# Will this change to a Trainium2 kernel pass its check?

The kernel runs 3 model parts in a row (tinystar, lstm, stablelm) on the 8 cores of one Trainium2 chip. It is written with Tile and Bass and kept as a source tree under src/, which a build step joins into one file. The check builds it, runs it in the instruction-level simulator with the race detector on, and compares the outputs with a reference. The source before the change passes.

## The change

~~~diff
--- a/src/common/plan.py
+++ b/src/common/plan.py
@@ -1,7 +1,7 @@
 SBUF_BYTES = 192 * 1024
 BANK_BYTES = 2048
 SLOT = 9216
-SLOTS = 7
+SLOTS = 8
 SPOTS = {}
 def _lay(first, table, limit=SBUF_BYTES):
     for name, size in table:
@@ -42,7 +42,6 @@
     ("hid", 6144),
     ("rows", 9728),
     ("wkv", 1536),
-    ("keys_raw", 12288),
 ])
 _share("const_raw", "hid")
 _share("kv", "mixed")
@@ -63,15 +62,14 @@
     ("scores", 2048),
     ("top", 256),
     ("spread_max", 512),
-], SPOTS["keys_raw"][0])
+])
 _share("y0", "sx")
 _share("x_raw", "query_blocks")
 _share("y2_mine", "v_new")
 _share("smix", "spread_max")
-SPOTS["smix_all"] = (SPOTS["keys_raw"][0], 4096)
-SPOTS["y2"] = (SPOTS["keys_raw"][0] + 4096, 4096)
-LATE_WEIGHTS = {"w_in": 0, "w_back": 8192, "lstm_o": 16384, "so": 18432, "sq": 26624, "sk": 34816, "sv": 43008}
-_lay(_ring + 51200, [
+LATE_WEIGHTS = {"sk": 0, "sv": 8192, "w_in": 36864, "w_back": 45056, "lstm_o": 53248, "so": 55296, "sq": 63488}
+_gap = _ring + 16384
+_lay(_gap, [
     ("sxn", 2048),
     ("sh", 4096),
     ("qk", 2048),
@@ -79,17 +77,21 @@
     ("product", 1024),
     ("sq", 512),
     ("angles_cast", 64),
-], _keys)
-_lay(_ring + 51200, [
+], _gap + 20480)
+_lay(_gap, [
     ("shifted", 2048),
     ("weight_blocks", 4096),
     ("new_diagonal", 1024),
     ("srec", 2048),
     ("smix_half", 2048),
     ("sx_mine", 512),
-], _keys)
+    ("smix_all", 4096),
+    ("y2", 4096),
+], _gap + 20480)
 def values_spot(group):
-    return ("ring", LATE_WEIGHTS["sq"] + 4096 * group) if group < 6 else ("keys", 4096 * (group - 6))
+    if group < 6:
+        return "ring", 4096 * group if group < 4 else LATE_WEIGHTS["sq"] + 4096 * (group - 4)
+    return "keys", 4096 * (group - 6)
 BANKS = {
     "wide": (0, 2, 2),
     "queries": (0, 1, 2),
--- a/src/loads.py
+++ b/src/loads.py
@@ -12,12 +12,12 @@
     kv1, q1, o1, up1, down1 = tinystar.loads(ins, 1)
     return [
         kv0, q0,
-        Gate("kv0"), o0, up0[0], keys[0], up0[1], keys[1], up0[2], keys[2], up0[3], *down0[:2], kv1, keys[3], keys[4],
-        *down0[2:], keys[5], q1, o1, up1[0],
-        Gate("kv1"), keys[6], *up1[1:3], keys[7], up1[3], keys[8], keys[9], *down1[:2], keys[10], down1[2], keys[11],
-        down1[3], w_in, w_back, lstm_o, keys[12],
-        Gate("xt"), keys[13], keys[14],
-        Gate("state0"), keys[15], sq,
-        Gate("state1"), sk, sv, so, *values,
+        Gate("kv0"), o0, *up0[:2], *keys[0:2], *up0[2:], down0[0], keys[2], down0[1], kv1, keys[3], down0[2], keys[4],
+        down0[3], q1, keys[5], o1, keys[6], *up1[:2],
+        Gate("kv1"), *keys[7:9], *up1[2:], *keys[9:11], *down1[:2], keys[11], down1[2], *keys[12:16], down1[3],
+        w_in, w_back, lstm_o, so, sq,
+        Gate("xt"), sk,
+        Gate("state0"), sv,
+        Gate("state1"), *values,
     ]
 
--- a/src/stablelm/cache.py
+++ b/src/stablelm/cache.py
@@ -2,14 +2,13 @@
 from src.common.stream import Load
 from src.common.types import BF16, P
 from src.stablelm.config import GROUP_SEQS, GROUPS, SEQS
-RAW = 3
 def group(cache, g):
     view = cache[:, :, :, :].rearrange("b h (sh sl) e -> (h sh) b (sl e)", sl=4)
     return view[:, g * GROUP_SEQS : (g + 1) * GROUP_SEQS, :]
 def flat(tile):
     return tile[:].rearrange("p b a n -> p b (a n)")
 def key_load(ins, g):
-    return Load(f"keys{g}", [P, GROUP_SEQS, 2, P], [(flat, group(ins["stablelm_k_past"], g))], "keys_raw", 4096 * (g % RAW))
+    return Load(f"keys{g}", [P, GROUP_SEQS, 2, P], [(flat, group(ins["stablelm_k_past"], g))], "keys", 4096 * g)
 def value_load(ins, g):
     return Load(f"values{g}", [P, GROUP_SEQS, 2, P], [(flat, group(ins["stablelm_v_past"], g))], *values_spot(g))
 class Keys:
@@ -17,14 +16,13 @@
         self.core, self.tiles, self.role = core, [], role
     def turn(self, engines="VS"):
         core, nc, g = self.core, self.core.nc, len(self.tiles)
-        raw = core.stream.get(f"keys{g}", ahead=1)
-        tile = core.arena.tile("keys", [P, GROUP_SEQS, 2, P], BF16, at=4096 * g, name=f"keys{g}")
+        tile = core.stream.get(f"keys{g}", ahead=1)
         self.tiles.append(tile)
         for half in range(2):
             bank = core.arena.bank(self.role, [P, 4, 2, P], BF16, turn=half, name=f"keys_bank{g}{half}")
             for b in range(4):
                 for a in range(2):
-                    nc.tensor.transpose(bank[:, b, a, :], raw[:, 4 * half + b, a, :], core.consts.eye[:])
+                    nc.tensor.transpose(bank[:, b, a, :], tile[:, 4 * half + b, a, :], core.consts.eye[:])
             copy = nc.vector.tensor_copy if engines[half] == "V" else nc.scalar.copy
             copy(tile[:, 4 * half : 4 * half + 4, :, :], bank[:])
             yield 0.6
~~~

## Review

The change moves keys in place, drops keys_raw, adds a ring slot and reorders loads. First question: which files does src/ hold, so that the plan, stream and stage code can be opened?

~~~text
$ wc -l src/*
    1 src/NAME
  206 src/build.py
   24 src/common/arena.py
   46 src/common/consts.py
   20 src/common/core.py
   33 src/common/exchange.py
    6 src/common/matmul.py
   14 src/common/norm.py
    7 src/common/order.py
  105 src/common/plan.py
   53 src/common/stream.py
   15 src/common/tasks.py
   20 src/common/transpose.py
    9 src/common/types.py
   33 src/common/vectors.py
   22 src/loads.py
    4 src/lstm/config.py
   34 src/lstm/layer.py
   40 src/lstm/output.py
   26 src/lstm/state.py
   50 src/lstm/step.py
   19 src/lstm/weights.py
   19 src/main.py
   48 src/schedule.py
   95 src/stablelm/attend.py
   37 src/stablelm/cache.py
   12 src/stablelm/config.py
   26 src/stablelm/layer.py
   22 src/stablelm/output.py
   76 src/stablelm/project.py
   23 src/stablelm/weights.py
  111 src/tinystar/attend.py
   14 src/tinystar/config.py
   31 src/tinystar/handover.py
   47 src/tinystar/layer.py
   45 src/tinystar/project.py
   32 src/tinystar/residual.py
   26 src/tinystar/weights.py
 1451 total
~~~

The listing showed src/common/plan.py with 105 lines and src/common/stream.py with 53. This read asks how plan.py places the regions, what _keys and _ring are, and which names share the bytes of keys_raw.

~~~text
$ cat -n src/common/plan.py | sed -n '1,80p'
1	SBUF_BYTES = 192 * 1024
2	BANK_BYTES = 2048
3	SLOT = 9216
4	SLOTS = 7
5	SPOTS = {}
6	def _lay(first, table, limit=SBUF_BYTES):
7	    for name, size in table:
8	        assert name not in SPOTS and first % 32 == 0, name
9	        SPOTS[name] = (first, size)
10	        first += size
11	    assert first <= limit, f"{table[-1][0]} ends at {first}, {first - limit} bytes too far"
12	    return first
13	def _share(name, owner):
14	    SPOTS[name] = SPOTS[owner]
15	_ring = _lay(0, [
16	    ("fixed", 32),
17	    ("consts", 2688),
18	    ("gains", 384),
19	    ("stable_gains", 128),
20	    ("angles", 32),
21	    ("rows_late", 2816),
22	    ("small", 1024),
23	    ("state", 3072),
24	    ("cell", 768),
25	    ("state_mine", 384),
26	    ("h0", 2048),
27	    ("c0", 256),
28	])
29	_keys = _lay(_ring, [("ring", SLOT * SLOTS)])
30	_work = _lay(_keys, [("keys", 65536)])
31	_lay(_work, [
32	    ("kt", 4096),
33	    ("vo", 2048),
34	    ("qt", 3072),
35	    ("x", 3072),
36	    ("xn", 1536),
37	    ("h", 1536),
38	    ("kv_all", 2048),
39	    ("pt", 3072),
40	    ("mix", 1536),
41	    ("mixed", 768),
42	    ("hid", 6144),
43	    ("rows", 9728),
44	    ("wkv", 1536),
45	    ("keys_raw", 12288),
46	])
47	_share("const_raw", "hid")
48	_share("kv", "mixed")
49	_share("x_first", "mix")
50	_share("gains_rows", "x")
51	_share("stable_gains_rows", "pt")
52	_share("y0t", "hid")
53	_late = _lay(_work, [
54	    ("xt", 9216),
55	    ("x_mine", 1536),
56	    ("step", 3456),
57	    ("y1_mine", 2048),
58	    ("y1", 4096),
59	    ("outputs", 12288),
60	    ("sx", 2048),
61	    ("query_blocks", 2048),
62	    ("v_new", 512),
63	    ("scores", 2048),
64	    ("top", 256),
65	    ("spread_max", 512),
66	], SPOTS["keys_raw"][0])
67	_share("y0", "sx")
68	_share("x_raw", "query_blocks")
69	_share("y2_mine", "v_new")
70	_share("smix", "spread_max")
71	SPOTS["smix_all"] = (SPOTS["keys_raw"][0], 4096)
72	SPOTS["y2"] = (SPOTS["keys_raw"][0] + 4096, 4096)
73	LATE_WEIGHTS = {"w_in": 0, "w_back": 8192, "lstm_o": 16384, "so": 18432, "sq": 26624, "sk": 34816, "sv": 43008}
74	_lay(_ring + 51200, [
75	    ("sxn", 2048),
76	    ("sh", 4096),
77	    ("qk", 2048),
78	    ("turning", 1024),
79	    ("product", 1024),
80	    ("sq", 512),
~~~

This read asks how stream.py issues loads, assigns ring slots, handles gates and which engine queue carries each load.

~~~text
$ cat -n src/common/stream.py | sed -n '1,53p'
1	from src.common.order import SYNC
2	from src.common.plan import SLOT, SLOTS
3	from src.common.types import BF16
4	SEMAPHORES = 12
5	RUN, SHORT_RUN = 1536, 256
6	class Load:
7	    def __init__(self, name, shape, parts, spot=None, at=0, run=RUN):
8	        self.name, self.shape, self.parts, self.spot, self.at, self.run = name, shape, parts, spot, at, run
9	class Gate:
10	    def __init__(self, name):
11	        self.name = name
12	class Stream:
13	    def __init__(self, core, items):
14	        self.core, self.items, self.next, self.slot, self.count = core, list(items), 0, 0, 0
15	        self.landed = [core.tc.alloc_semaphore(f"landed{i}") for i in range(SEMAPHORES)]
16	        self.tiles, self.marks, self.gate = {}, {}, None
17	    def open(self, name, mark):
18	        self.marks[name] = mark
19	    def start(self, name):
20	        while name not in self.tiles:
21	            self._step()
22	    def run_ahead(self, count):
23	        for _ in range(count):
24	            if self.next == len(self.items) or (isinstance(self.items[self.next], Gate) and self.items[self.next].name not in self.marks):
25	                return
26	            self._step()
27	    def get(self, name, ahead=4):
28	        self.start(name)
29	        self.run_ahead(ahead)
30	        return self.tiles[name]
31	    def _step(self):
32	        item, core = self.items[self.next], self.core
33	        self.next += 1
34	        if isinstance(item, Gate):
35	            self.gate = self.marks[item.name]
36	            return
37	        if item.spot is None:
38	            spot, at = "ring", self.slot % SLOTS * SLOT
39	            self.slot += 1
40	        else:
41	            spot, at = item.spot, item.at
42	        tile = core.arena.tile(spot, item.shape, BF16, at=at, name=f"w_{item.name}")
43	        landed = self.landed[self.count % SEMAPHORES]
44	        self.count += 1
45	        done = {(landed, 16 * len(item.parts)): [tile[:]]}
46	        with core.tc.tile_critical(name=f"load_{item.name}", done=done) as section:
47	            for pick, source in item.parts:
48	                core.nc.sync.dma_start(out=pick(tile), in_=source, max_dma_last_dim=item.run).then_inc(landed, 16)
49	        if self.gate is not None:
50	            core.tc.add_manual_dep(section, self.gate.ins.name, SYNC, reason="bulk loads wait for the exchange")
51	        self.tiles[item.name] = tile
52	def whole(tile):
53	    return tile[:]
~~~

The listing showed src/tinystar/layer.py. This read asks how the layer of tinystar turns the keys, and where those turns stand among its stages.

~~~text
$ cat -n src/tinystar/layer.py | sed -n '1,47p'
1	from concourse import bass
2	from src.common.types import BF16, F32, P
3	from src.tinystar.attend import Attention
4	from src.tinystar.config import HEAD, HEADS, LAYERS, TOKENS, WIDTH
5	from src.tinystar.project import keys_and_values, normed, queries
6	from src.tinystar.residual import attention_output, feed_forward
7	def load_tokens(core, ins):
8	    raw = core.arena.tile("x_first", [P, WIDTH], BF16, name="x_first")
9	    rows = ins["tinystar_x"].rearrange("(m c) d -> c m d", c=8)
10	    core.nc.sync.dma_start(out=raw[:], in_=rows[bass.ds(core.pid, 1), :, :].squeeze(0))
11	    return raw
12	def padded(core):
13	    arena, nc = core.arena, core.nc
14	    qt = arena.tile("qt", [P, TOKENS * HEADS], BF16, name="qt")
15	    kt = [arena.tile("kt", [P, 8, P], BF16, at=2048 * v, name=f"kt{v}") for v in range(2)]
16	    core.vo = arena.tile("vo", [P, 8, P], BF16, name="vo")
17	    nc.gpsimd.memset(qt[HEAD:P, :], 0.0)
18	    for v in range(2):
19	        nc.gpsimd.memset(kt[v][HEAD:P, :, :], 0.0)
20	    nc.gpsimd.memset(kt[1][HEAD : HEAD + 3, :, :], 1.0)
21	    nc.gpsimd.memset(core.vo[:, :, HEAD : HEAD + 1], 1.0)
22	    return qt, kt
23	def run(core, x, turn_keys):
24	    raw, x = x, core.arena.tile("x", [P, WIDTH], F32, name="x")
25	    for i in range(LAYERS):
26	        h = normed(core, x if i else raw, i, "g_a", "b_a", f"a{i}")
27	        if i == 0:
28	            core.nc.scalar.copy(x[:], raw[:])
29	            qt, kt = padded(core)
30	        every = keys_and_values(core, i, h)
31	        queries(core, i, h, qt)
32	        attention = Attention(core, i, qt, kt)
33	        if i == 0:
34	            core.consts.cast("step", "spread", "split")
35	            core.stable_gains.turn("turn_keys")
36	            core.warm(6, "total")
37	        else:
38	            turn_keys(1, "VS")
39	            core.warm(4, "total")
40	        attention.take(every)
41	        mix = attention.run()
42	        attention_output(core, i, x, mix)
43	        turn_keys(2, "SS")
44	        h = normed(core, x, i, "g_m", "b_m", f"m{i}")
45	        feed_forward(core, i, x, h, lambda: turn_keys(1, "VV"), 1 + i)
46	        turn_keys(2, "SS")
47	    return x
~~~

stream.py lines 38 to 48 showed ring slots turning modulo SLOTS for loads without a spot, with the DMA on nc.sync. This read asks which loads tinystar/weights.py builds, with their parts and spots.

~~~text
$ cat -n src/tinystar/weights.py | sed -n '1,26p'
1	from src.common.stream import Gate, Load, whole
2	from src.common.types import P
3	from src.tinystar.config import HEAD, HIDDEN, KT, LAYERS, WIDTH
4	CHUNKS = HIDDEN // WIDTH
5	def spread(ap):
6	    return ap.rearrange("(p k) n -> p k n", p=P)
7	def loads(ins, i):
8	    w = {k: ins[f"tinystar_w_{k}"][i] for k in ("q", "k", "v", "o", "up", "down")}
9	    kv = Load(f"kv{i}", [P, KT, 2 * HEAD], [
10	        (lambda t: t[:, :, 0:HEAD], spread(w["k"])),
11	        (lambda t: t[:, :, HEAD : 2 * HEAD], spread(w["v"])),
12	    ], spot="wkv")
13	    q = Load(f"q{i}", [P, KT, WIDTH], [(whole, spread(w["q"]))])
14	    o = Load(f"o{i}", [P, KT, WIDTH], [(whole, w["o"].rearrange("(k p) n -> p k n", p=P))])
15	    ups, downs = [], []
16	    for j in range(CHUNKS):
17	        cut = slice(j * WIDTH, (j + 1) * WIDTH)
18	        ups.append(Load(f"up{i}{j}", [P, KT, WIDTH], [(whole, spread(w["up"][:, cut]))]))
19	        downs.append(Load(f"down{i}{j}", [P, KT, WIDTH], [(whole, spread(w["down"][cut, :]))]))
20	    return kv, q, o, ups, downs
21	def column_vectors(ins):
22	    up = ins["tinystar_b_up"][:, :].rearrange("l (u n) -> (l u) n", u=CHUNKS)
23	    return [(k, ins[f"tinystar_{k}"][:, :]) for k in ("g_a", "b_a", "g_m", "b_m")] + [("b_up", up)]
24	def row_vectors(ins):
25	    flat = lambda k: ins[f"tinystar_{k}"][:, :].rearrange("l n -> (l n)").unsqueeze(0)
26	    return [(k, flat(k)) for k in ("b_k", "b_v", "b_q", "b_o", "b_down")]
~~~

The listing showed src/stablelm/attend.py. This read asks which tiles attend.py takes, in which order, and where the gap tiles and the values are read.

~~~text
$ cat -n src/stablelm/attend.py | sed -n '1,80p'
1	from src.common.types import ACT, ALU, BF16, F32, P, X
2	from src.stablelm.config import GROUP_SEQS, HEAD, HEADS, SCALE, SEQS
3	CHUNK = 32
4	def quadrant(ap, h):
5	    return ap[32 * h : 32 * (h + 1)]
6	def scores(core, keys, queries):
7	    arena, nc = core.arena, core.nc
8	    out = arena.tile("scores", [P, SEQS, 4], F32, name="scores")
9	    for first in range(0, SEQS, CHUNK):
10	        bank = arena.bank("late", [P, CHUNK, 2, 2, HEADS], F32, turn=first // CHUNK, name=f"scores{first}")
11	        for b in range(first, first + CHUNK):
12	            for a in range(2):
13	                moving = queries[:, b, :, :, :].rearrange("p s i j -> p (s i j)")
14	                stationary = keys.tiles[b // GROUP_SEQS][:, b % GROUP_SEQS, a, :]
15	                target = bank[:, b - first, a, :, :].rearrange("p s h -> p (s h)")
16	                nc.tensor.matmul(target, stationary, moving, start=True, stop=True)
17	            if b % 16 == 15:
18	                yield 0.9
19	        for h in range(HEADS):
20	            source = quadrant(bank[:], h)[:, :, :, :, h].rearrange("p b a s -> p b (a s)")
21	            (nc.scalar.copy if h % 2 else nc.vector.tensor_copy)(quadrant(out[:, first : first + CHUNK, :], h), source)
22	    return out
23	def maxima(core, s, new):
24	    arena, nc, eye = core.arena, core.nc, core.consts.eye
25	    top = arena.tile("top", [P, SEQS], BF16, name="top")
26	    nc.vector.tensor_reduce(top[:], s[:], X, ALU.max)
27	    turned = arena.bank("odd", [P, HEADS, 32], BF16, name="top_turned")
28	    nc.tensor.transpose(turned[:].rearrange("b h s -> b (h s)"), top[:], eye[:])
29	    most = arena.tile("small", [P, HEADS], F32, at=448, name="most")
30	    nc.vector.tensor_reduce(most[:], turned[:], X, ALU.max)
31	    negative = arena.tile("small", [P, HEADS], BF16, at=480, name="negative")
32	    nc.vector.tensor_tensor(most[:], most[:], new[:], ALU.max)
33	    nc.vector.tensor_scalar(negative[:], most[:], -1.0, None, ALU.mult)
34	    wide = arena.tile("top", [P, HEADS, 32], BF16, name="top_wide")
35	    nc.vector.tensor_copy(wide[:], negative[:].unsqueeze(2).to_broadcast([P, HEADS, 32]))
36	    back = arena.bank("late", [P, SEQS], BF16, name="top_back")
37	    nc.tensor.transpose(back[:], wide[:].rearrange("b h s -> b (h s)"), eye[:])
38	    spread = arena.tile("spread_max", [P, SEQS], F32, name="spread_max")
39	    nc.vector.tensor_copy(spread[:], back[:])
40	    return negative, spread
41	def cleared_weights(core):
42	    out = core.arena.tile("weight_blocks", [P, SEQS, 4, HEADS], BF16, name="weight_blocks")
43	    core.nc.gpsimd.memset(out[:], 0.0)
44	    return out
45	def cache_weights(core, s, spread, out):
46	    arena, nc = core.arena, core.nc
47	    shifted = arena.tile("shifted", [P, SEQS, 4], F32, name="shifted")
48	    for part in (slice(0, 64), slice(64, 128)):
49	        top = spread[:, part].unsqueeze(2).to_broadcast([P, 64, 4])
50	        nc.vector.tensor_tensor(shifted[:, part, :], s[:, part, :], top, ALU.add)
51	        for h in range(HEADS):
52	            nc.scalar.activation(quadrant(out[:, part, :, h], h), quadrant(shifted[:, part, :], h), ACT.Exp, scale=SCALE)
53	def new_weights(core, new, negative):
54	    arena, nc = core.arena, core.nc
55	    shifted = arena.tile("small", [P, HEADS], F32, at=512, name="new_shifted")
56	    nc.vector.tensor_tensor(shifted[:], new[:], negative[:], ALU.add)
57	    weight = arena.tile("small", [P, HEADS], F32, at=544, name="new_weight")
58	    nc.scalar.activation(weight[:], shifted[:], ACT.Exp, scale=SCALE)
59	    out = arena.tile("new_diagonal", [P, SEQS, HEADS], BF16, name="new_diagonal")
60	    shape = [P, SEQS, HEADS]
61	    eye, weight = core.consts.eye[:].unsqueeze(2).to_broadcast(shape), weight[:].unsqueeze(1).to_broadcast(shape)
62	    nc.vector.tensor_tensor(out[:], eye, weight, ALU.mult)
63	    return out
64	def mixed(core, weights, diagonal, v_new):
65	    arena, nc = core.arena, core.nc
66	    mm = lambda *args, **flags: nc.tensor.matmul(*args, skip_group_check=True, **flags)
67	    total = arena.bank("odd", [P, SEQS, HEADS], F32, name="stotal")
68	    ones = core.consts.ones[:]
69	    for q in range(4):
70	        nc.tensor.matmul(total[:], ones, weights[:, :, q, :], start=q == 0, stop=False)
71	    nc.tensor.matmul(total[:], ones, diagonal[:], start=False, stop=True)
72	    rec = arena.tile("srec", [HEAD, SEQS, HEADS], F32, name="srec")
73	    nc.vector.reciprocal(rec[:], total[0:HEAD, :, :])
74	    out = arena.tile("smix", [P, 2, SEQS], BF16, name="smix_sb")
75	    for half in range(2):
76	        part = slice(64 * half, 64 * (half + 1))
77	        mix = arena.bank("late", [P, 64, 2, HEADS], F32, turn=half, name=f"smix{half}")
78	        for b in range(64 * half, 64 * (half + 1)):
79	            tile = core.stream.get(f"values{b // GROUP_SEQS}", ahead=1)
80	            for a in range(2):
~~~

plan.py places sxn, sh, qk and the rest of that table in the gap. This read asks which loads stablelm/project.py fetches and which gap tiles it writes.

~~~text
$ cat -n src/stablelm/project.py | sed -n '1,76p'
1	from src.common.matmul import accumulate
2	from src.common.norm import normalize
3	from src.common.types import ACT, ALU, BF16, F32, P, X
4	from src.stablelm.config import BLOCKS, EPS, HEAD, HEADS, MINE, ROTARY, SEQS, UNIQUE
5	def take_rows(core, first, second):
6	    x = core.arena.tile("sx", [P, UNIQUE], BF16, name="sx")
7	    core.nc.gpsimd.tensor_copy(x[0:96, :], first[:].rearrange("s r u -> s (r u)"))
8	    core.nc.vector.tensor_copy(x[96:P, :], second[0:32, :, :].rearrange("s r u -> s (r u)"))
9	    return x
10	def normed(core, x):
11	    arena, nc = core.arena, core.nc
12	    xn = arena.tile("sxn", [P, UNIQUE], BF16, name="sxn")
13	    normalize(core, xn[:], x[:], UNIQUE, EPS, "s", chunk=512)
14	    h = arena.tile("sh", [P, 2, BLOCKS, SEQS], BF16, name="sh")
15	    view = xn[:].rearrange("t (p k) -> t k p", k=BLOCKS)
16	    banks = [arena.bank("late", [P, BLOCKS // 2, SEQS], BF16, turn=j, name=f"sh_bank{j}") for j in range(2)]
17	    for k in range(BLOCKS):
18	        nc.tensor.transpose(banks[k // 4][:, k % 4, :], view[:, k, :], core.consts.eye[:])
19	    for k in range(BLOCKS // 2):
20	        for a in range(2):
21	            for j in (k, k + 4):
22	                source, out = banks[j // 4][:, j % 4, :], h[:, a, j, :]
23	                gain, bias = core.stable_gains.at("g", a, j), core.stable_gains.at("b", a, j)
24	                if j < 4:
25	                    nc.vector.tensor_scalar(out, source, gain, bias, ALU.mult, ALU.add)
26	                else:
27	                    nc.scalar.activation(out, source, ACT.Identity, bias=bias, scale=gain)
28	    return h
29	def queries_keys_values(core, h):
30	    bank = core.arena.bank("qkv", [P, 3, MINE], F32, name="sqkv_bank")
31	    ones = core.consts.ones[0:1, 0:SEQS]
32	    for i, name in enumerate(("q", "k", "v")):
33	        w = core.stream.get(f"s{name}")
34	        pairs = [(h[:, a, k, :], w[:, BLOCKS * a + k, :]) for a in range(2) for k in range(BLOCKS)]
35	        accumulate(core.nc, bank[:, i, :], pairs + [(ones, core.rows_late.at(f"s_b_{name}", 0, MINE))])
36	        yield 2.1
37	    return bank
38	def rotated(core, bank, angles):
39	    arena, nc = core.arena, core.nc
40	    qk = arena.tile("qk", [P, 2 * HEADS, HEAD], F32, name="qk")
41	    source = bank[:, 0:2, :].rearrange("b i (h e) -> b (i h) e", e=HEAD)
42	    nc.scalar.copy(qk[:, :, 2 * ROTARY :], source[:, :, 2 * ROTARY :])
43	    shape = [P, 2 * HEADS, ROTARY]
44	    cos, sin = (angles[:, i, :].unsqueeze(1).to_broadcast(shape) for i in range(2))
45	    lo, hi = source[:, :, 0:ROTARY], source[:, :, ROTARY : 2 * ROTARY]
46	    part = lambda i: arena.tile("turning", shape, F32, at=256 * i, name=f"turning{i}")
47	    a, b, c, d = (part(i) for i in range(4))
48	    nc.vector.tensor_tensor(a[:], lo, cos, ALU.mult)
49	    nc.vector.tensor_tensor(b[:], hi, sin, ALU.mult)
50	    nc.vector.tensor_tensor(c[:], hi, cos, ALU.mult)
51	    nc.vector.tensor_tensor(d[:], lo, sin, ALU.mult)
52	    nc.vector.tensor_tensor(qk[:, :, 0:ROTARY], a[:], b[:], ALU.subtract)
53	    nc.vector.tensor_tensor(qk[:, :, ROTARY : 2 * ROTARY], c[:], d[:], ALU.add)
54	    return qk
55	def new_scores(core, qk):
56	    arena, nc = core.arena, core.nc
57	    product = arena.tile("product", [P, HEADS, HEAD], F32, name="product")
58	    nc.vector.tensor_tensor(product[:], qk[:, 0:HEADS, :], qk[:, HEADS:, :], ALU.mult)
59	    out = arena.tile("small", [P, HEADS], F32, at=384, name="new_scores")
60	    nc.vector.tensor_reduce(out[:], product[:], X, ALU.add)
61	    return out
62	def turned_queries(core, qk):
63	    arena, nc = core.arena, core.nc
64	    out = arena.tile("query_blocks", [P, SEQS, 2, 2, 2], BF16, name="query_blocks")
65	    nc.gpsimd.memset(out[:], 0.0)
66	    q = arena.tile("sq", [P, MINE], BF16, name="sq")
67	    nc.vector.tensor_copy(q[:].rearrange("b (h e) -> b h e", e=HEAD), qk[:, 0:HEADS, :])
68	    bank = arena.bank("odd", [P, 2, SEQS], BF16, name="sq_bank")
69	    for i in range(2):
70	        nc.tensor.transpose(bank[:, i, :], q[:, i * P : (i + 1) * P], core.consts.eye[:])
71	    for half in range(2):
72	        for par in range(2):
73	            target = out[half * HEAD : (half + 1) * HEAD, :, half, :, par].rearrange("e b i -> e i b")
74	            source = bank[par * HEAD : (par + 1) * HEAD, :, :]
75	            (nc.vector.tensor_copy if par else nc.scalar.copy)(target, source)
76	    return out
~~~

cache.py fetches keys with ahead=1, and project.py line 33 fetches sq, sk and sv in that order, each running ahead by four. This read asks how residual.py fetches up and down, since that moves the stream pointer.

~~~text
$ cat -n src/tinystar/residual.py | sed -n '1,32p'
1	from src.common.matmul import accumulate, columns
2	from src.common.types import ACT, ALU, BF16, F32, P
3	from src.tinystar.config import HIDDEN, KT, PAIRS, TOKENS, WIDTH
4	PER_BANK = 3
5	def add_projected(core, x, lhs, rhs, n, bias, tag):
6	    nc, ones = core.nc, core.consts.ones[0:1, 0:TOKENS]
7	    for turn, (lo, hi) in enumerate(columns(WIDTH, WIDTH // 2)):
8	        bank = core.arena.bank("queries", [P, WIDTH // 2], F32, turn=turn, name=f"{tag}_bank{turn}")
9	        accumulate(nc, bank[:], [(lhs(k), rhs(k, lo, hi)) for k in range(n)] + [(ones, bias(lo, hi))])
10	        nc.vector.tensor_tensor(x[:, lo:hi], x[:, lo:hi], bank[:], ALU.add)
11	def attention_output(core, i, x, mix):
12	    w = core.stream.get(f"o{i}")
13	    bias = lambda lo, hi: core.rows.at("b_o", WIDTH * i + lo, hi - lo)
14	    add_projected(core, x, lambda k: mix[:, k, :], lambda k, lo, hi: w[:, k, lo:hi], PAIRS, bias, f"o{i}")
15	def feed_forward(core, i, x, h, spare, times):
16	    arena, nc = core.arena, core.nc
17	    hid = arena.tile("hid", [P, HIDDEN // P, TOKENS], BF16, name=f"hid{i}")
18	    for first in range(0, HIDDEN // P, PER_BANK):
19	        bank = arena.bank("up", [P, PER_BANK, TOKENS], F32, turn=first // PER_BANK, name=f"up{i}{first}_bank")
20	        for j in range(first, first + PER_BANK):
21	            w = core.stream.get(f"up{i}{j // KT}")
22	            columns = w[:].rearrange("p k (q j) -> p k j q", j=KT)[:, :, j % KT, :]
23	            accumulate(nc, bank[:, j % PER_BANK, :], [(columns[:, k, :], h[:, k, :]) for k in range(KT)])
24	        if first in (18, 9)[:times]:
25	            spare()
26	        for j in range(first, first + PER_BANK):
27	            bias = core.gains.at("b_up", HIDDEN // WIDTH * i + j // KT, j % KT)
28	            nc.scalar.activation(hid[:, j, :], bank[:, j % PER_BANK, :], ACT.Gelu_apprx_tanh, bias=bias)
29	    weights = [core.stream.get(f"down{i}{j}") for j in range(HIDDEN // WIDTH)]
30	    rhs = lambda k, lo, hi: weights[k // KT][:, k % KT, lo:hi]
31	    bias = lambda lo, hi: core.rows.at("b_down", WIDTH * i + lo, hi - lo)
32	    add_projected(core, x, lambda k: hid[:, k, :], rhs, HIDDEN // P, bias, f"down{i}")
~~~

This read asks in which order stablelm/layer.py runs projection, scores, values and output.

~~~text
$ cat -n src/stablelm/layer.py | sed -n '1,26p'
1	from src.common.types import BF16, P
2	from src.stablelm import attend, project
3	from src.stablelm.config import MINE
4	from src.stablelm.output import output, own_rows
5	from src.stablelm.weights import cast_angles
6	def task(core, keys, angles, first, second, out):
7	    arena, nc = core.arena, core.nc
8	    x = project.take_rows(core, first, second)
9	    h = project.normed(core, x)
10	    yield 5.0
11	    bank = yield from project.queries_keys_values(core, h)
12	    qk = project.rotated(core, bank, cast_angles(core, angles))
13	    v_new = arena.tile("v_new", [P, MINE], BF16, name="v_new")
14	    nc.vector.tensor_copy(v_new[:], bank[:, 2, :])
15	    new = project.new_scores(core, qk)
16	    queries = project.turned_queries(core, qk)
17	    own = own_rows(core, x)
18	    yield 4.0
19	    s = yield from attend.scores(core, keys, queries)
20	    weights = attend.cleared_weights(core)
21	    negative, spread = attend.maxima(core, s, new)
22	    attend.cache_weights(core, s, spread, weights)
23	    diagonal = attend.new_weights(core, new, negative)
24	    yield 6.0
25	    mix = yield from attend.mixed(core, weights, diagonal, v_new)
26	    output(core, own, mix, out)
~~~

stablelm/layer.py line 26 calls output. This read asks how y2, which now lies in the gap, is written and which fetch precedes it.

~~~text
$ cat -n src/stablelm/output.py | sed -n '1,22p'
1	from concourse import bass
2	from src.common.exchange import gather, send_to_first, store_on_first
3	from src.common.matmul import accumulate
4	from src.common.types import ALU, BF16, F32, P
5	from src.stablelm.config import KT, MINE, SEQS
6	def own_rows(core, x):
7	    own = core.arena.tile("sx_mine", [P, MINE], BF16, name="sx_mine")
8	    core.nc.sync.dma_start(out=own[:], in_=x[:, bass.ds((core.pid % 4) * MINE, MINE)])
9	    return own
10	def output(core, own, mix, out):
11	    arena, nc = core.arena, core.nc
12	    every = arena.tile("smix_all", [P, 8, 2, SEQS], BF16, name="smix_all")
13	    flat = mix[:].rearrange("p i b -> p (i b)")
14	    gather(core.tc, every[:].rearrange("p r i b -> p r (i b)"), flat, "R p f -> S p R f", stream="rows")
15	    w = core.stream.get("so")
16	    bank = arena.bank("late", [P, MINE], F32, name="y2_bank")
17	    accumulate(nc, bank[:], [(every[:, k // 2, k % 2, :], w[:, k, :]) for k in range(KT)])
18	    mine = arena.tile("y2_mine", [P, MINE], BF16, name="y2_mine")
19	    nc.vector.tensor_tensor(mine[:], bank[:], own[:], ALU.add)
20	    rows = arena.tile("y2", [P, 8, MINE], BF16, name="y2")
21	    send_to_first(core, rows[:], lambda rank: rows[:, rank, :], mine[:])
22	    store_on_first(core, nc.sync, out[:, :], rows[:].rearrange("b r f -> b (r f)"))
~~~

stablelm/layer.py line 26 and stablelm/output.py lines 12 to 22 placed the users of smix_all and y2 after the projection. This search asks which docs pages state how tiles placed on the same bytes are ordered.

~~~text
$ grep -rnE 'done=|done=\{|offset=|manual_schedule.*(tile|memory|release)|same bytes|overlap.*tile|tile.*overlap|released' docs
(library or docs, not printed)
~~~

The docs search pointed to docs/trainium-docs/programming-models/02-tile.md lines 48 to 62 for offsets. This read asks for the rule in full: what a tile's first write waits for.

~~~text
$ cat -n docs/trainium-docs/programming-models/02-tile.md | sed -n '46,64p'
(library or docs, not printed)
~~~

02-tile.md line 48 showed that a first write waits for the last use of earlier tiles on its bytes. The forecast rests on placement, stream order and in-place turning.

## Verdict

1. The change adds an eighth ring slot, turns keys in place, reorders loads and moves late tiles into the ring.
2. Memory: the ring grows 9216 bytes and keys_raw frees 12288. Late weights end at 63488 + 8192 = 71680 of 73728. The gap spans 16384 to 36864, clear of sk, sv and w_in; its second table takes 11776 + 8192 = 19968 of 20480.
3. In-place keys: cache.py transposes a half into PSUM before copying it back, so that copy depends on its transposes. Scores read the same tile.
4. Early overwrite: project.py line 33 fetches sq, running ahead to values0-3 on sk and sv before those are read. 02-tile.md line 48 makes first writes wait for earlier tiles' last use; residual.py line 21 already relies on this.
5. Blocked sync queue, weighed most: w_in waits for up10, sq for up13; key groups turned before those reads stand earlier in the list. values6-11 wait for scores of keys0-5. The own_rows DMA behind them is needed at output.py line 19, after scores.
6. Gates: kv1, xt, state0 and state1 are opened before run_ahead passes them (stream.py line 24); sk and sv precede values.
7. smix_all and y2 lie on down13's bytes, last read in layer 1. The collectives' handshake code was not read; likely safe.

Forecast: passes.

## The check

~~~text
tile_stack_tinystar_lstm_stablelm.py: 36 modules, 1282 lines
Relative error of output 0 in the simulator: 4.516e-03
Relative error of output 1 in the simulator: 4.788e-03
Relative error of output 2 in the simulator: 5.883e-03
1 passed
~~~

## What the pass rests on

The check passed, with errors near 5e-03 on the three outputs, so the question of whether the changed kernel passes is answered yes. The break tests whether safety rests on keys9 standing ahead of sq in the load list of src/loads.py: does the build stop when that order is reversed?

The place of keys9 before sq on the sync queue guards against a cycle. In layer 1 the tensor engine turns keys9 at first == 18, after j = 18 to 20 and before j = 21 to 23 of up13. The sq tile, bytes 63488 to 71680 of the ring, overlaps up13 in slot 7, so its load waits for up13's last read. With keys9 behind sq in the queue, the transposes wait for keys9, keys9 for sq, and sq for matmuls behind the transposes. Tile's scheduler should find this deadlock at the build.

~~~diff
--- a/src/loads.py
+++ b/src/loads.py
@@ -14,8 +14,8 @@
         kv0, q0,
         Gate("kv0"), o0, *up0[:2], *keys[0:2], *up0[2:], down0[0], keys[2], down0[1], kv1, keys[3], down0[2], keys[4],
         down0[3], q1, keys[5], o1, keys[6], *up1[:2],
-        Gate("kv1"), *keys[7:9], *up1[2:], *keys[9:11], *down1[:2], keys[11], down1[2], *keys[12:16], down1[3],
-        w_in, w_back, lstm_o, so, sq,
+        Gate("kv1"), *keys[7:9], *up1[2:], keys[10], *down1[:2], keys[11], down1[2], *keys[12:16], down1[3],
+        w_in, w_back, lstm_o, so, sq, keys[9],
         Gate("xt"), sk,
         Gate("state0"), sv,
         Gate("state1"), *values,
~~~

Tile's scheduler likely stops the build with a deadlock: the load of sq waits for up13's last matmul, which stands behind the keys9 transposes, which wait for a load queued behind sq.

~~~text
tile_stack_tinystar_lstm_stablelm.py: 36 modules, 1282 lines
E   concourse.bass_interp.DeadlockException: Deadlock detected!
E   Tile w_sq_1691 (needed by I-4493, InstRemoteWaitInc from src/common/stream.py:46) is waiting for a slot of tag 'offset=77120 bytes=8192 bufs=1 align_bytes=32' of pool 'arena' (bufs=1); live tiles on the bytes of that tag's free slots: w_up13_1195.
E   If tiles on the same bytes must be live at the same time, give one of them other bytes, for example with offset= or a larger ring window.
Core 0 deadlocked waiting for tile slot w_sq_1691 (space=SB, bytes=1048576, tag=Some("offset=77120 bytes=8192 bufs=1 align_bytes=32_arena_95")) in I-4493
(cores stuck: [0]; every core's waits and its program are in check.log)
1 failed
~~~

## Why

The changed kernel passed with keys9 listed ahead of sq in src/loads.py; src/common/stream.py issues both loads on nc.sync. The tile w_sq shares bytes with w_up13, and src/tinystar/residual.py turns keys9 in layer 1 at first == 18, before the last matmuls that read up13. With keys9 moved behind sq, Tile's scheduler stopped the build: w_sq was waiting for a slot on whose bytes w_up13 was live. The printed message does not name keys9; its part in the cycle is inferred from the source. The runs do not isolate the in-place turning, the eighth slot or the late tiles moved into the ring.

In these runs, both sources that passed list keys9 ahead of sq, and the one that listed it behind sq deadlocked at the build.

Read before the verdict: src/common/plan.py:1-80, src/common/stream.py:1-53, src/tinystar/layer.py:1-47, src/tinystar/weights.py:1-26, src/stablelm/attend.py:1-80, src/stablelm/project.py:1-76, src/tinystar/residual.py:1-32, src/stablelm/layer.py:1-26, src/stablelm/output.py:1-22, docs/trainium-docs/programming-models/02-tile.md:46-64.
